# Will this change to a Trainium2 kernel pass its check?

The kernel runs 4 model parts in a row (lintf, samvit, mingru, tinystar) on the 8 cores of one Trainium2 chip. It is written with Tile and Bass and kept as a source tree under src/, which a build step joins into one file. The check builds it, runs it in the instruction-level simulator with the race detector on, and compares the outputs with a reference. The source before the change passes.

## The change

~~~diff
--- a/src/common/consts.py
+++ b/src/common/consts.py
@@ -9,6 +9,7 @@
     ("const", "flag_state", [P, 1], F32),
     ("const", "flag_k", [P, 1], F32),
     ("const", "flag_sums", [P, 1], F32),
+    ("const", "flag_normed", [P, 1], F32),
     ("const", "flag_z", [P, 1], F32),
 ]
 def make(k, s):
--- a/src/common/norm.py
+++ b/src/common/norm.py
@@ -13,11 +13,9 @@
     if who == "act":
         return s.act.activation(out, in_, ACT.Identity, bias=b, scale=g, after=after)
     return s.dve.tensor_scalar(out, in_, g, b, OP.mult, OP.add, after=after)
-def feature_norm(k, s, tag, x, xb, h, kts, width, eps, gain, shift, banks, after, idle=(0, 0, 0)):
+def squares(k, s, tag, x, xb, kts, width, shift, banks, after, idle=(0, 0, 0)):
     _, nd, n = x.shape
-    nk = len(kts)
-    sq, t, rstd = k.t[f"{tag}_sq"], k.t[f"{tag}_t"], k.t[f"{tag}_rstd"]
-    src, m = x, after[0]
+    sq, src, m = k.t[f"{tag}_sq"], x, after[0]
     if shift is not None:
         tot = bank(k, banks[0], [P, n])
         m = mm.chain(s.pe, ((tot, k.t["ones"][:], xb[:, kt, :]) for kt in kts), after=[after[1]])
@@ -29,13 +27,21 @@
     var = bank(k, banks[1], [P, n])
     m = mm.chain(s.pe, ((var, k.t["ones"][:], sq[:, kt, :]) for kt in kts), after=[m], last=[sq])
     mm.idle(k, s, idle[1], idle[2])
+    return centred, m
+def normalize(k, s, tag, x, h, kts, width, eps, gain, shift, banks, after=(None, None)):
+    _, nd, n = x.shape
+    nk = len(kts)
+    t, rstd, src = k.t[f"{tag}_t"], k.t[f"{tag}_rstd"], x if shift is None else k.t[f"{tag}_c"][:]
     for lo, hi in ((0, nd), (nd, nk)):
         if hi > lo:
-            g = s.dve.tensor_tensor(t[:, lo:hi, :], src[:, kts[lo] : kts[lo] + hi - lo, :], vectors.spread(k, gain, lo, hi, n), OP.mult, after=[centred])
-    m = inverse_root(k, s, rstd[:], var, 1.0 / width, eps, [m], last=[k.banks[banks[1]]])
+            g = s.dve.tensor_tensor(t[:, lo:hi, :], src[:, kts[lo] : kts[lo] + hi - lo, :], vectors.spread(k, gain, lo, hi, n), OP.mult, after=[after[0]])
+    m = inverse_root(k, s, rstd[:], bank(k, banks[1], [P, n]), 1.0 / width, eps, [after[1]], last=[k.banks[banks[1]]])
     out = h if shift is None else t
-    m = s.dve.tensor_tensor(out[:, 0:nk, :], t[:, 0:nk, :], spread(rstd[:], nk, n), OP.mult, after=[m, g])
+    m = s.dve.tensor_tensor(out[:, 0:nk, :], t[:, 0:nk, :], spread(rstd[:], nk, n), OP.mult, after=[g, m])
     if shift is not None:
         m = s.dve.tensor_tensor(h[:, 0:nk, :], t[:, 0:nk, :], vectors.spread(k, shift, 0, nk, n), OP.add, after=[m])
     return [m] * nk
+def feature_norm(k, s, tag, x, xb, h, kts, width, eps, gain, shift, banks, after, idle=(0, 0, 0)):
+    marks = squares(k, s, tag, x, xb, kts, width, shift, banks, after, idle)
+    return normalize(k, s, tag, x, h, kts, width, eps, gain, shift, banks, marks)
 
--- a/src/lintf/second.py
+++ b/src/lintf/second.py
@@ -18,6 +18,14 @@
     ready = norm.feature_norm(k, s, "lin", x2[:], x2b[:], k.t["lin_hn"], range(KT), WIDTH, EPS, "lintf_g_m", "lintf_b_m", b["norm"], (xf, xb), idle)
     s.holds(x2, x2b, *(k.t["lin_" + n] for n in ("sq", "c", "t", "rstd", "hn")), k.t["ones"], k.t[EPS], k.t["cols_lintf"])
     return ready
+def norm_piece(k, s, half, first):
+    b, x2, n = plan.REST[half], k.t["lin_x2"], "lin"
+    if first:
+        norm.squares(k, s, n, x2[:], k.t["lin_x2b"][:], range(KT), WIDTH, "lintf_b_m", b["norm"], (None, None))
+        s.holds(x2, k.t["lin_x2b"], k.t["lin_sq"], k.t["lin_c"], k.t["ones"], k.banks[b["norm"][1]])
+    else:
+        norm.normalize(k, s, n, x2[:], k.t["lin_hn"], range(KT), WIDTH, EPS, "lintf_g_m", "lintf_b_m", b["norm"])
+        s.holds(*(k.t["lin_" + n] for n in ("c", "t", "rstd", "hn")), k.t[EPS], k.t["cols_lintf"])
 def up(k, s, ring, ready=(None,) * KT):
     h, hid = k.t["lin_hn"], k.t["lin_hid"]
     w = mm.column_blocks([k.w["lin_up0"], k.w["lin_up1"]], 8)
--- a/src/schedule.py
+++ b/src/schedule.py
@@ -77,9 +77,9 @@
 def first_half_output(k):
     with section(k, "lin_output0") as s:
         lin_second.output(k, s, 0, None)
-def first_half_norm(k):
+def first_half_norm(k, first):
     with section(k, "lin_norm0") as s:
-        lin_second.normed(k, s, 0, None, None)
+        lin_second.norm_piece(k, s, 0, first)
 def first_half_mlp(k):
     with section(k, "lin_mlp0") as s:
         ring = Ring(*lin_plan.REST[0]["ring"])
@@ -114,45 +114,49 @@
         sam_second.up(k, s, "o")
     with section(k, "min_gain") as s:
         stats.fold_gain(k, s, vectors.columns(k, s, "mingru", 0))
+    with section(k, "tin_pair_keys") as s:
+        tin_keys.pair_keys(k, s)
     with section(k, "sam_sums") as s:
         s.raises(k.t["flag_sums"], s.act)
         sam_second.sums(k, s)
     exchange.pair_swap(k, "sums", [(k.t["sam_recv"][:], k.t["sam_send"][:])])
-    take(2, "flag_sums")
+    take(3, "flag_sums")
     with section(k, "sam_own") as s:
         sam_second.own(k, s)
     first_half_output(k)
-    with section(k, "tin_pair_keys") as s:
-        tin_keys.pair_keys(k, s)
+    first_half_norm(k, True)
     tables.use(k, "ln_exp")
 def mingru(k, take):
     with section(k, "sam_finish") as s:
-        stats.normed(k, s, sam_second.finish(k, s, 4))
+        sam_second.finish(k, s, 4)
+    exchange.all_gather(k, "x", k.t["min_x"][:], k.t["sam_y"][:, 0:4, :].rearrange(FLAT), "R p c -> S p R c")
+    with section(k, "min_stats") as s:
+        s.raises(k.t["flag_normed"], s.dve)
+        stats.normed(k, s, None)
     exchange.all_gather(k, "normed", k.t["min_h"][:], k.t["min_sh"][:].rearrange(FLAT), "R p c -> S p R c")
-    exchange.all_gather(k, "x", k.t["min_x"][:], k.t["sam_y"][:, 0:4, :].rearrange(FLAT), "R p c -> S p R c")
-    take(2, "min_h")
-    first_half_norm(k)
+    take(2, "flag_normed", pause=1.5)
+    first_half_norm(k, False)
     tables.use(k, "silu")
-    with section(k, "sam_rows") as s:
-        rows.to_rows(k, s, k.t["sam_y"], k.t["sam_rows"][:], sam_plan.ROWS)
-        s.holds(k.t["sam_y"], k.t["sam_rows"], k.t["ident"])
-    with section(k, "tin_cols") as s:
-        vectors.columns(k, s, "tinystar", 1)
     with section(k, "tin_turn") as s:
         tin_keys.turn(k, s, range(6))
+    with section(k, "tin_cols") as s:
+        vectors.columns(k, s, "tinystar", 4)
+    with section(k, "sam_rows") as s:
+        rows.to_rows(k, s, k.t["sam_y"], k.t["sam_rows"][:], sam_plan.ROWS, copy=s.dve.tensor_copy)
+        s.holds(k.t["sam_y"], k.t["sam_rows"], k.t["ident"])
     with section(k, "min_gates") as s:
         s.raises(k.t["flag_z"], s.dve)
         gates.run(k, s)
     tables.use(k, "gelu")
     exchange.all_to_all(k, "z", k.t["min_z"][:], k.t["min_zs"][:].rearrange(FLAT), "R p (S c) -> S p R c")
-    take(5, "flag_z", pause=1.5)
+    take(4, "flag_z")
     with section(k, "min_own") as s:
         own.run(k, s)
+    with section(k, "tin_pair_values") as s:
+        tin_keys.pair_values(k, s)
     first_half_mlp(k)
     outputs.send(k, "y1")
     outputs.send(k, "y0", 0)
-    with section(k, "tin_pair_values") as s:
-        tin_keys.pair_values(k, s)
     take(2)
     outputs.store(k, "y1")
     outputs.store(k, "y0")
--- a/src/setup.py
+++ b/src/setup.py
@@ -11,9 +11,10 @@
     for half in range(2):
         rows = k.ins["lintf_x"][ds(pid * 64 + half * 512, 64), :]
         k.sp.dma_start(out=k.t["lin_x"][half * 64 : half * 64 + 64, :], in_=rows)
-    take(2)
+    take(1)
+    vectors.load(k, "lintf", k.sp)
+    take(1)
     tables.use(k, "ln_exp")
-    vectors.load(k, "lintf", k.sp)
     sam_bias.load(k, k.sp)
     with section(k, "consts") as s:
         mm.idle(k, s, 18, 0, [consts.make(k, s)])
--- a/src/tinystar/keys.py
+++ b/src/tinystar/keys.py
@@ -15,18 +15,18 @@
     for name in ("q", "kn", "vn"):
         s.pool.memset(k.t["tin_" + name][:], 0.0)
     s.holds(m, *(k.t["tin_" + n] for n in ("q", "kn", "vn")))
-def pair_up(k, s, copy, name, slot):
+def pair_up(k, s, name, slot):
     main = k.w[name].rearrange("p (c a) (j e) -> p c a j e", a=2, e=64)
     dst = slot[:, 0:3840].rearrange("p (c j a e) -> p c j a e", c=PAIRS, j=MAIN, a=2)
     for a in range(2):
-        copy(dst[:, :, :, a, :], main[:, :, a])
+        s.dve.tensor_copy(dst[:, :, :, a, :], main[:, :, a])
     k.w[name + "2"], k.w[name + "2_tail"] = dst, slot[:, 3840:4608].rearrange("p (c e) -> p c e", c=PAIRS)
     s.holds(slot, k.slot_of[name])
     return k.w[name + "2_tail"]
 def pair_keys(k, s):
-    tail = pair_up(k, s, s.act.copy, "tin_k", k.slot_of["lin_wo"])
+    tail = pair_up(k, s, "tin_k", k.slot_of["lin_wo"])
     for a in (0, 64):
-        s.act.copy(tail[:, :, a : a + 64], k.w["tin_k_tail"])
+        s.dve.tensor_copy(tail[:, :, a : a + 64], k.w["tin_k_tail"])
 def turn(k, s, pairs):
     main, tail, kt, tt = k.w["tin_k2"], k.w["tin_k2_tail"], k.t["tin_kt"], k.t["tin_tt"]
     ring = Ring(*plan.TURN)
@@ -35,13 +35,13 @@
         ps = bank(k, b, [P, 6, P], BF)
         tiles = [(ps[:, j, :], main[:, c, j].rearrange("p a e -> p (a e)")) for j in range(MAIN)] + [(ps[:, MAIN, :], tail[:, c, :])]
         m = mm.transposes(s.pe, tiles, k.t["ident"][:], after=credit)
-        copy = (s.dve.tensor_copy, s.act.copy)[c % 2]
+        copy = (s.dve.tensor_copy, s.act.copy)[c % 3 == 1]
         copy(kt[:, c], ps[:, 0:MAIN], after=[m])
         ring.free(b, copy(tt[:, c], ps[:, MAIN]))
     s.holds(kt, tt, k.t["ident"], k.slot_of["lin_wo"], *(k.banks[b] for b in plan.TURN))
 def pair_values(k, s):
-    tail = pair_up(k, s, s.pool.tensor_copy, "tin_v", k.slot_of["tin_k"])
-    s.pool.memset(tail, 0.0)
+    tail = pair_up(k, s, "tin_v", k.slot_of["tin_k"])
+    m = s.dve.memset(tail, 0.0)
     for a in (0, 64):
-        s.pool.tensor_copy(tail[a : a + 64, :, a : a + 64], k.w["tin_v_tail"][a : a + 64])
+        s.dve.tensor_copy(tail[a : a + 64, :, a : a + 64], k.w["tin_v_tail"][a : a + 64], after=[m])
 
~~~

## Review

The change moves norm, key pairing, exchange and take orders. What does src/schedule.py show of the section order, of take and of the flags before the change?

~~~text
$ cat -n src/schedule.py | sed -n '1,80p'
1	from contextlib import ExitStack
2	from src import outputs, setup
3	from src.common import arena, consts, exchange, rows, tables, vectors
4	from src.common.kit import Kit
5	from src.common.ring import Ring
6	from src.common.section import section
7	from src.common.stream import Stream
8	from src.lintf import loads as lin_loads
9	from src.lintf import mix, norm_in, query, state
10	from src.lintf import plan as lin_plan
11	from src.lintf import second as lin_second
12	from src.mingru import gates, own, stats
13	from src.mingru import loads as min_loads
14	from src.mingru import plan as min_plan
15	from src.mingru import second as min_second
16	from src.samvit import attention as sam_attention
17	from src.samvit import bias as sam_bias
18	from src.samvit import loads as sam_loads
19	from src.samvit import plan as sam_plan
20	from src.samvit import project_in
21	from src.samvit import second as sam_second
22	from src.tinystar import attention as tin_attention
23	from src.tinystar import keys as tin_keys
24	from src.tinystar import loads as tin_loads
25	from src.tinystar import plan as tin_plan
26	from src.tinystar import queries
27	from src.tinystar import second as tin_second
28	SLOTS = 16
29	FLAT = "p a b -> p (a b)"
30	ORDER = [*range(16), 0, 6, 7, 8, 9, 10, 11, 12, 13, 1, 2]
31	PLANS = (consts.PLAN, vectors.PLAN, lin_plan.TENSORS, sam_plan.TENSORS, min_plan.TENSORS, tin_plan.TENSORS)
32	def run(tc, ins, outs):
33	    with ExitStack() as es:
34	        k = Kit(tc, ins, outs)
35	        es.enter_context(arena.placed(k, PLANS, SLOTS, min_plan.APART))
36	        k.gathers = outputs.gathers(k)
37	        es.enter_context(exchange.opened(k, k.gathers))
38	        es.enter_context(tc.manual_schedule())
39	        groups = [*lin_loads.loads(ins), *sam_loads.loads(ins), *min_loads.loads(ins), *tin_loads.loads(ins)]
40	        groups[14:14] = [tin_loads.past(ins, "k")]
41	        groups[17:17] = [tin_loads.past(ins, "v")]
42	        take = Stream(k, groups, ORDER).take
43	        setup.first(k, take)
44	        lintf(k, take)
45	        samvit(k, take)
46	        mingru(k, take)
47	        tinystar(k, take)
48	def lintf(k, take):
49	    with section(k, "lin_in") as s:
50	        s.raises(k.t["flag_state"], s.act, s.dve)
51	        state.run(k, s, norm_in.run(k, s, norm_in.stats(k, s)))
52	    exchange.all_gather(k, "state", k.t["lin_parts"][:], k.t["lin_part"][:].rearrange(FLAT), "R p c -> S p R c")
53	    take(7, "flag_state", pause=1.5)
54	    with section(k, "lin_q") as s:
55	        query.run(k, s)
56	    with section(k, "sam_bias_in") as s:
57	        sam_bias.prepare(k, s)
58	    vectors.load(k, "samvit", k.pool)
59	    vectors.load(k, "mingru", k.pool)
60	    setup.zeros(k)
61	    with section(k, "cols_lintf") as s:
62	        vectors.columns(k, s, "lintf", 2)
63	    k.filler = sam_bias.filler(k)
64	    with section(k, "lin_attend1") as s:
65	        x2 = lin_second.output(k, s, 1, mix.mixed(k, s, 1, mix.state(k, s)))
66	        ready = lin_second.normed(k, s, 1, *x2)
67	        tables.use(k, "gelu")
68	        ring = Ring(*lin_plan.REST[1]["ring"])
69	        sam_bias.collect(k, s, ring)
70	        lin_second.down(k, s, ring, 1, x2[0], lin_second.up(k, s, ring, ready))
71	    tables.use(k, "ln_exp")
72	    with section(k, "cols_samvit") as s:
73	        vectors.columns(k, s, "samvit", 3)
74	def first_half_mixed(k):
75	    with section(k, "lin_mixed0") as s:
76	        mix.mixed(k, s, 0)
77	def first_half_output(k):
78	    with section(k, "lin_output0") as s:
79	        lin_second.output(k, s, 0, None)
80	def first_half_norm(k):
~~~

Lines 31 to 47 show arena.placed laying out the plans with min_plan.APART, and a manual schedule with a Stream of 16 slots driven by take. What order do the remaining sections of src/schedule.py have?

~~~text
$ cat -n src/schedule.py | sed -n '80,159p'
80	def first_half_norm(k):
81	    with section(k, "lin_norm0") as s:
82	        lin_second.normed(k, s, 0, None, None)
83	def first_half_mlp(k):
84	    with section(k, "lin_mlp0") as s:
85	        ring = Ring(*lin_plan.REST[0]["ring"])
86	        marks = lin_second.up(k, s, ring)
87	        tables.use(k, "ln_exp")
88	        m = lin_second.down(k, s, ring, 0, None, marks)
89	        rows.to_rows(k, s, k.t["lin_y0"], k.t["lin_rows0"][:], lin_plan.REST[0]["rows"], [m])
90	        s.holds(k.t["lin_rows0"])
91	def samvit(k, take):
92	    with section(k, "sam_norm") as s:
93	        project_in.normed(k, s)
94	    with section(k, "sam_k") as s:
95	        s.raises(k.t["flag_k"], s.act)
96	        project_in.keys(k, s)
97	    exchange.pair_swap(k, "k", [(k.t["sam_k"][:, 1], k.t["sam_k"][:, 0])])
98	    take(7, "flag_k")
99	    with section(k, "sam_v") as s:
100	        project_in.values(k, s)
101	    exchange.pair_swap(k, "v", [(k.t["sam_v"][64:128, :], k.t["sam_v"][0:64, :])])
102	    with section(k, "sam_q") as s:
103	        project_in.queries(k, s)
104	        rows.to_rows(k, s, k.t["lin_y1"], k.t["lin_rows1"][:], lin_plan.REST[1]["rows"])
105	        s.holds(k.t["lin_rows1"], k.t["lin_y1"])
106	    outputs.send(k, "y0", 1)
107	    vectors.load(k, "tinystar", k.pool)
108	    first_half_mixed(k)
109	    with section(k, "sam_attention") as s:
110	        sam_second.attend(k, s, sam_attention.run(k, s))
111	    exchange.pair_swap(k, "hidden_in", [(k.t["sam_hp"][:], k.t["sam_ho"][:])])
112	    tables.use(k, "gelu")
113	    with section(k, "sam_up_own") as s:
114	        sam_second.up(k, s, "o")
115	    with section(k, "min_gain") as s:
116	        stats.fold_gain(k, s, vectors.columns(k, s, "mingru", 0))
117	    with section(k, "sam_sums") as s:
118	        s.raises(k.t["flag_sums"], s.act)
119	        sam_second.sums(k, s)
120	    exchange.pair_swap(k, "sums", [(k.t["sam_recv"][:], k.t["sam_send"][:])])
121	    take(2, "flag_sums")
122	    with section(k, "sam_own") as s:
123	        sam_second.own(k, s)
124	    first_half_output(k)
125	    with section(k, "tin_pair_keys") as s:
126	        tin_keys.pair_keys(k, s)
127	    tables.use(k, "ln_exp")
128	def mingru(k, take):
129	    with section(k, "sam_finish") as s:
130	        stats.normed(k, s, sam_second.finish(k, s, 4))
131	    exchange.all_gather(k, "normed", k.t["min_h"][:], k.t["min_sh"][:].rearrange(FLAT), "R p c -> S p R c")
132	    exchange.all_gather(k, "x", k.t["min_x"][:], k.t["sam_y"][:, 0:4, :].rearrange(FLAT), "R p c -> S p R c")
133	    take(2, "min_h")
134	    first_half_norm(k)
135	    tables.use(k, "silu")
136	    with section(k, "sam_rows") as s:
137	        rows.to_rows(k, s, k.t["sam_y"], k.t["sam_rows"][:], sam_plan.ROWS)
138	        s.holds(k.t["sam_y"], k.t["sam_rows"], k.t["ident"])
139	    with section(k, "tin_cols") as s:
140	        vectors.columns(k, s, "tinystar", 1)
141	    with section(k, "tin_turn") as s:
142	        tin_keys.turn(k, s, range(6))
143	    with section(k, "min_gates") as s:
144	        s.raises(k.t["flag_z"], s.dve)
145	        gates.run(k, s)
146	    tables.use(k, "gelu")
147	    exchange.all_to_all(k, "z", k.t["min_z"][:], k.t["min_zs"][:].rearrange(FLAT), "R p (S c) -> S p R c")
148	    take(5, "flag_z", pause=1.5)
149	    with section(k, "min_own") as s:
150	        own.run(k, s)
151	    first_half_mlp(k)
152	    outputs.send(k, "y1")
153	    outputs.send(k, "y0", 0)
154	    with section(k, "tin_pair_values") as s:
155	        tin_keys.pair_values(k, s)
156	    take(2)
157	    outputs.store(k, "y1")
158	    outputs.store(k, "y0")
159	    with section(k, "min_attend") as s:
~~~

How does src/common/arena.py decide which tensors share bytes?

~~~text
$ cat -n src/common/arena.py | sed -n '1,80p'
1	from contextlib import contextmanager
2	from src.common.kit import BF, F32, P
3	PRIVATE = ("const", "recv", "keys")
4	SHARED = ("even", "odd")
5	SLOT = 4608
6	def size_of(shape, dtype):
7	    n = 4 if dtype == F32 else 2
8	    for s in shape[1:]:
9	        n *= s
10	    return (n + 31) // 32 * 32
11	def layout(plans, slots):
12	    end = {r: 0 for r in PRIVATE + SHARED}
13	    spots = {}
14	    for plan in plans:
15	        at = {r: end[r] if r in PRIVATE else 0 for r in end}
16	        for region, name, shape, dtype, *over in plan:
17	            assert name not in spots, name
18	            if over:
19	                spots[name] = spots[over[0]]
20	                continue
21	            spots[name] = (region, at[region])
22	            at[region] += size_of(shape, dtype)
23	        for r in end:
24	            end[r] = max(end[r], at[r])
25	    base, total = {}, slots * SLOT * 2
26	    for r in PRIVATE + SHARED:
27	        base[r], total = total, total + end[r]
28	    return {name: base[region] + at for name, (region, at) in spots.items()}, total
29	def check_apart(plans, spots, apart):
30	    size = {name: size_of(shape, dtype) for plan in plans for _, name, shape, dtype, *_ in plan}
31	    for ones, others in apart:
32	        for a in ones:
33	            for b in others:
34	                assert spots[a] + size[a] <= spots[b] or spots[b] + size[b] <= spots[a], (a, b)
35	@contextmanager
36	def placed(k, plans, slots, apart=()):
37	    nc = k.nc
38	    spots, total = layout(plans, slots)
39	    check_apart(plans, spots, apart)
40	    with nc.sbuf_tensor("arena", [P, total // 2], BF) as arena:
41	        base = nc.lookup_mloc(arena).addr
42	        for plan in plans:
43	            for _, name, shape, dtype, *_ in plan:
44	                k.t[name] = nc.alloc_sbuf_tensor_at(name, list(shape), dtype, offset=base + spots[name])
45	        k.slots = [nc.alloc_sbuf_tensor_at(f"slot{i}", [P, SLOT], BF, offset=base + i * SLOT * 2) for i in range(slots)]
46	        k.banks = [nc.alloc_psum_tensor(f"bank{i}", [P, 512], F32) for i in range(8)]
47	        yield
48	def bank(k, i, shape, dtype=F32, base=0):
49	    n = 1
50	    for s in shape[1:]:
51	        n *= s
52	    ap = k.banks[i][:, :]
53	    if dtype == BF:
54	        ap = ap.bitcast(BF)
55	    ap = ap[base : base + shape[0], 0:n]
56	    if len(shape) == 3:
57	        ap = ap.rearrange("p (a b) -> p a b", a=shape[1])
58	    return ap
~~~

The lines showed that the shared regions even and odd restart at offset 0 for each plan, while the private regions const, recv and keys continue, and that only the listed pairs are asserted apart. The diff splits feature_norm into squares and normalize. Which regions and banks does src/lintf/plan.py give lin_sq, lin_c, lin_t, lin_rstd and REST[0] norm?

~~~text
$ cat -n src/lintf/plan.py | sed -n '1,80p'
1	from src.common.kit import BF, F32, P
2	TENSORS = [
3	    ("even", "lin_x", [P, 512], BF),
4	    ("even", "lin_st", [P, 6], F32),
5	    ("even", "lin_mv", [P, 2], F32),
6	    ("even", "lin_rs", [P, 1], F32),
7	    ("even", "lin_xn", [P, 512], BF),
8	    ("even", "lin_h", [P, 4, P], BF),
9	    ("even", "lin_min", [P, 512], F32),
10	    ("even", "lin_k", [P, 512], BF),
11	    ("even", "lin_v", [P, 4, 129], BF),
12	    ("even", "lin_part", [P, 4, 65], BF),
13	    ("recv", "lin_parts", [P, 8, 260], BF),
14	    ("even", "lin_q", [P, 4, P], BF),
15	    ("even", "lin_sbd", [P, 4, P], BF),
16	    ("even", "lin_ksum", [P, 4, 1], F32),
17	    ("even", "lin_qk", [P, 4, 64], BF),
18	    ("even", "lin_r", [P, 4, 64], F32, "lin_xn"),
19	    ("even", "lin_mix", [P, 4, 64], BF),
20	    ("even", "lin_x2", [P, 4, 64], F32),
21	    ("even", "lin_x2b", [P, 4, 64], BF, "lin_xn"),
22	    ("even", "lin_sq", [P, 4, 64], BF),
23	    ("even", "lin_c", [P, 4, 64], F32, "lin_k"),
24	    ("even", "lin_t", [P, 4, 64], F32, "lin_v"),
25	    ("even", "lin_rstd", [P, 64], F32, "lin_part"),
26	    ("even", "lin_hn", [P, 4, 64], BF),
27	    ("even", "lin_hid", [P, 16, 64], BF, "lin_min"),
28	    ("even", "lin_y0", [P, 4, 64], BF),
29	    ("even", "lin_y1", [P, 4, 64], BF),
30	    ("even", "lin_rows1", [64, 512], BF, "lin_h"),
31	]
32	TP, COLS, K, V, STATE, Q, TOTAL = (0, 1, 4, 5), 7, 2, 3, (4, 5), 6, 7
33	REST = {
34	    1: dict(den=0, num=1, out=2, norm=(3, 4), ring=(7, 5, 6), rows=0),
35	    0: dict(den=0, num=1, out=2, norm=(3, 0), ring=(1, 2, 3), rows=0),
36	}
~~~

The shared regions are reused per plan, and APART comes from the mingru plan. What regions, overlays, APART pairs and banks does src/mingru/plan.py list?

~~~text
$ cat -n src/mingru/plan.py | sed -n '1,80p'
1	from src.common.kit import BF, F32, P
2	TENSORS = [
3	    ("recv", "min_h", [P, 8, 256], BF),
4	    ("recv", "min_x", [P, 8, 256], BF),
5	    ("odd", "min_sh", [P, 4, 64], BF),
6	    ("odd", "min_srs", [P, 64], F32),
7	    ("recv", "min_z", [P, 8, 40], BF),
8	    ("odd", "min_ssq", [P, 4, 64], BF),
9	    ("even", "min_own", [P, 4, 40], BF),
10	    ("const", "min_halfb", [P, 1], F32),
11	    ("even", "min_th", [P, 320], F32),
12	    ("even", "min_feed", [P, 320], F32),
13	    ("even", "min_side", [P, 320], F32),
14	    ("even", "min_keep", [P, 320], F32),
15	    ("even", "min_shut", [P, 320], F32),
16	    ("even", "min_trail", [P, 320], F32),
17	    ("even", "min_zs", [P, 8, 40], BF),
18	    ("even", "min_x2", [P, 4, 40], F32),
19	    ("even", "min_x2b", [P, 4, 40], BF),
20	    ("even", "min_sq", [P, 4, 40], BF),
21	    ("even", "min_t", [P, 4, 40], F32),
22	    ("even", "min_rstd", [P, 40], F32),
23	    ("even", "min_hm", [P, 4, 40], BF),
24	    ("even", "min_act", [P, 12, 40], F32, "min_th"),
25	    ("even", "min_hid", [P, 12, 40], BF, "min_keep"),
26	    ("even", "min_y", [P, 4, 40], BF),
27	    ("even", "min_rows", [40, 512], BF),
28	]
29	APART = [(("lin_x2", "lin_hn", "lin_hid", "lin_y0"), ("min_own", "min_zs")), (("lin_x2", "lin_hn"), ("min_th", "min_feed", "min_side", "min_keep", "min_shut", "min_trail"))]
30	STATS = 3
31	F, U, Y = 4, 5, 6
32	OUT, NORM = 7, (None, 0)
33	GATE, UP, DOWN, ROWS = 1, 2, 3, 4
~~~

The change adds norm_piece beside normed in src/lintf/second.py and runs the norm of the first half through it in two sections. Which tensors, holds and banks do output, normed, up and down in src/lintf/second.py use before the change?

~~~text
$ cat -n src/lintf/second.py | sed -n '1,70p'
1	from src.common import gelu, mm, norm, project
2	from src.common.kit import OP, P
3	from src.lintf import plan
4	from src.lintf.config import EPS, HT, KT, N, WIDTH
5	def output(k, s, half, mixed):
6	    b = plan.REST[half]
7	    x, mix, x2, x2b = k.t["lin_x"], k.t["lin_mix"], k.t["lin_x2"], k.t["lin_x2b"]
8	    residual = lambda m: (x[:, m * P : (m + 1) * P], k.t["ident"][:, half * N : half * N + N])
9	    w = mm.column_blocks([k.w["lin_wo"]], KT)
10	    out, m = project.project(k, s, b["out"], w, lambda kt: mix[:, kt, :], KT, KT, N, "lintf_b_o", residual, ready=lambda kt: [mixed])
11	    mm.idle(k, s, half, b["norm"][0])
12	    xb, xf = project.split_sum(k, s, "lin", out, b["out"], [m])
13	    s.holds(x, mix, x2, x2b, k.t["ident"], k.t["vec_lintf"], k.slot_of["lin_wo"])
14	    return xf, xb
15	def normed(k, s, half, xf, xb):
16	    b, x2, x2b = plan.REST[half], k.t["lin_x2"], k.t["lin_x2b"]
17	    idle = (3 * half, 4 * half, b["ring"][0])
18	    ready = norm.feature_norm(k, s, "lin", x2[:], x2b[:], k.t["lin_hn"], range(KT), WIDTH, EPS, "lintf_g_m", "lintf_b_m", b["norm"], (xf, xb), idle)
19	    s.holds(x2, x2b, *(k.t["lin_" + n] for n in ("sq", "c", "t", "rstd", "hn")), k.t["ones"], k.t[EPS], k.t["cols_lintf"])
20	    return ready
21	def up(k, s, ring, ready=(None,) * KT):
22	    h, hid = k.t["lin_hn"], k.t["lin_hid"]
23	    w = mm.column_blocks([k.w["lin_up0"], k.w["lin_up1"]], 8)
24	    marks = gelu.up(k, s, ring, lambda kt: h[:, kt, :], ready, w, KT, HT, N, "lintf_b_mup", hid)
25	    s.holds(h, hid, k.t["ident"], k.t["vec_lintf"], k.slot_of["lin_up0"], k.slot_of["lin_up1"])
26	    return marks
27	def down(k, s, ring, half, xf=None, ready=(None,) * HT):
28	    hid, y = k.t["lin_hid"], k.t[f"lin_y{half}"]
29	    w = mm.row_blocks([k.w["lin_down0"], k.w["lin_down1"]], 8)
30	    for _, b, out, m in gelu.down(k, s, ring, hid, ready, w, HT, KT, N, "lintf_b_mdown"):
31	        m = ring.free(b, s.dve.tensor_tensor(y[:], out, k.t["lin_x2"][:], OP.add, after=[m, xf], last=[k.banks[b]]))
32	    s.holds(hid, y, k.t["lin_x2"], k.t["ident"], k.t["vec_lintf"], k.slot_of["lin_down0"], k.slot_of["lin_down1"])
33	    return m
~~~

The diff drops the stats.normed call from sam_finish and calls it with None in a new section. What engine orders and marks does src/samvit/second.py give in sums, own and finish, and which tensors does it hold?

~~~text
$ cat -n src/samvit/second.py | sed -n '1,80p'
1	from src.common import gelu, mm, norm, project
2	from src.common.kit import OP
3	from src.common.ring import Ring
4	from src.samvit import plan
5	from src.samvit.config import EPS, FOLD, HT, KT, N, WIDTH
6	def attend(k, s, mixed):
7	    y, mix, x2, x2b, h = (k.t[n] for n in ("lin_y1", "sam_mix", "sam_x2", "sam_x2b", "sam_ho"))
8	    residual = lambda m: (k.t["ident"][:], y[:, FOLD[m], :])
9	    w = mm.column_blocks([k.w["sam_wo"]], KT)
10	    out, m = project.project(k, s, plan.OUT, w, lambda kt: mix[:, kt, :], KT, KT, N, "samvit_b_o", residual, ready=lambda kt: [mixed])
11	    xb, xf = project.split_sum(k, s, "sam", out, plan.OUT, [m])
12	    idle = (3, 4, plan.MLP[0])
13	    norm.feature_norm(k, s, "sam", x2[:], x2b[:], h, range(KT), WIDTH, EPS, "samvit_g_m", "samvit_b_m", plan.NORM_M, (xf, xb), idle)
14	    s.holds(y, mix, x2, x2b, h, *(k.t["sam_" + n] for n in ("sq", "c", "t", "rstd")), k.slot_of["sam_wo"])
15	    s.holds(*(k.t[n] for n in ("ident", "ones", EPS, "vec_samvit", "cols_samvit")))
16	def up(k, s, who):
17	    h, hid = k.t["sam_h" + who], k.t["sam_hid" + who]
18	    w = mm.column_blocks([k.w["sam_up0"], k.w["sam_up1"]], 6)
19	    ring = Ring(*plan.UP[who])
20	    s.holds(h, hid, k.t["ident"], k.t["vec_samvit"], k.slot_of["sam_up0"], k.slot_of["sam_up1"])
21	    return gelu.up(k, s, ring, lambda kt: h[:, kt, :], [None] * KT, w, KT, HT, N, "samvit_b_up", hid, per=4)
22	def down(k, s, who, ready, bias=None):
23	    s.holds(k.t["sam_hid" + who], k.slot_of["sam_down0"], k.slot_of["sam_down1"])
24	    w = mm.row_blocks([k.w["sam_down0"], k.w["sam_down1"]], 6)
25	    return gelu.down(k, s, Ring(*plan.DOWN[who]), k.t["sam_hid" + who], ready, w, HT, KT, N, bias, parts=2)
26	def sums(k, s):
27	    for lo, b, out, m in down(k, s, "p", up(k, s, "p")):
28	        s.act.copy(k.t["sam_send"][:, lo : lo + KT // 2, :], out, after=[m], last=[k.t["sam_send"], k.banks[b]])
29	def own(k, s):
30	    for lo, b, out, m in down(k, s, "o", [None] * HT, "samvit_b_down"):
31	        at = slice(lo, lo + KT // 2)
32	        s.dve.tensor_tensor(k.t["sam_own"][:, at, :], out, k.t["sam_x2"][:, at, :], OP.add, after=[m], last=[k.banks[b]])
33	    s.holds(k.t["sam_own"], k.t["sam_x2"], k.t["ident"], k.t["vec_samvit"])
34	def finish(k, s, first):
35	    y, own, recv = k.t["sam_y"], k.t["sam_own"], k.t["sam_recv"]
36	    marks = [s.dve.tensor_tensor(y[:, at, :], own[:, at, :], recv[:, at, :], OP.add) for at in (slice(0, first), slice(first, KT))]
37	    s.holds(y, own, recv)
38	    return marks[0]
~~~

The diff now passes None as the third argument of stats.normed. What does src/mingru/stats.py do with that argument, which banks does it use and what does it hold?

~~~text
$ cat -n src/mingru/stats.py | sed -n '1,60p'
1	from src.common import mm, norm, vectors
2	from src.common.arena import bank
3	from src.common.kit import ACT, OP, P
4	from src.mingru import plan
5	from src.mingru.config import EPS, KT, WIDTH
6	def fold_gain(k, s, cols):
7	    w = k.w["min_w3"]
8	    for kt in range(KT):
9	        s.dve.tensor_scalar(w[:, kt], w[:, kt], vectors.column(k, "mingru_g_a", kt), None, OP.mult, after=[cols])
10	    s.dve.tensor_scalar(k.t["min_halfb"][:], vectors.column(k, "mingru_b_f"), 1.5, 0.5, OP.add, OP.mult)
11	    s.holds(k.slot_of["min_w3"], k.t["min_halfb"], k.t["cols_mingru"])
12	def normed(k, s, m):
13	    x, sq, rs, sh = k.t["sam_y"][:, 0:KT, :], k.t["min_ssq"], k.t["min_srs"], k.t["min_sh"]
14	    m = s.act.activation(sq[:], x, ACT.Square, after=[m])
15	    var = bank(k, plan.STATS, [P, 64])
16	    m = mm.chain(s.pe, ((var, k.t["ones"][:], sq[:, kt, :]) for kt in range(KT)), after=[m])
17	    m = norm.inverse_root(k, s, rs[:], var, 1.0 / WIDTH, EPS, [m], last=[k.banks[plan.STATS]])
18	    m = s.dve.tensor_tensor(sh[:], x, norm.spread(rs[:], KT, 64), OP.mult, after=[m])
19	    s.holds(k.t["sam_y"], sq, rs, sh, k.t["ones"], k.t[EPS])
20	    return m
~~~

The lines showed REST[0] norm on banks (3, 0), STATS on bank 3, and lin_second.output reading k.w["lin_wo"], while pair_keys, per the diff, writes the slot of lin_wo and now precedes lin_output0. Hazards: that overwrite; bank 0 across the split. Which groups does src/lintf/loads.py put lin_wo in?

~~~text
$ cat -n src/lintf/loads.py | sed -n '1,40p'
1	from src.common.stream import cols, rows
2	def loads(ins):
3	    yield [("lin_wk", cols(ins["lintf_w_k"])), ("lin_wv", cols(ins["lintf_w_v"]))]
4	    yield [("lin_wq", cols(ins["lintf_w_q"])), ("lin_wo", cols(ins["lintf_w_o"]))]
5	    for i in range(2):
6	        yield [(f"lin_up{i}", cols(ins["lintf_w_mup"], i * 1024, i * 1024 + 1024))]
7	    for i in range(2):
8	        yield [(f"lin_down{i}", rows(ins["lintf_w_mdown"], i * 8, i * 8 + 8))]
~~~

The answer is line 4: lin_wq and lin_wo share group 1, so by ORDER slot 1. Each cols piece of a 512-row weight would span 2048 columns if 512 wide, leaving lin_wo behind lin_wq, inside pair_up's 0 to 4608. Where in all of src/ is lin_wo read, written, or assigned a slot again?

~~~text
$ grep -rnE 'lin_wo|slot_of\[name\]|k\.w\[name|k\.slots|first_half_output' src
src/tinystar/keys.py:19:    main = k.w[name].rearrange("p (c a) (j e) -> p c a j e", a=2, e=64)
src/tinystar/keys.py:23:    k.w[name + "2"], k.w[name + "2_tail"] = dst, slot[:, 3840:4608].rearrange("p (c e) -> p c e", c=PAIRS)
src/tinystar/keys.py:24:    s.holds(slot, k.slot_of[name])
src/tinystar/keys.py:25:    return k.w[name + "2_tail"]
src/tinystar/keys.py:27:    tail = pair_up(k, s, s.act.copy, "tin_k", k.slot_of["lin_wo"])
src/tinystar/keys.py:41:    s.holds(kt, tt, k.t["ident"], k.slot_of["lin_wo"], *(k.banks[b] for b in plan.TURN))
src/schedule.py:77:def first_half_output(k):
src/schedule.py:124:    first_half_output(k)
src/common/arena.py:45:        k.slots = [nc.alloc_sbuf_tensor_at(f"slot{i}", [P, SLOT], BF, offset=base + i * SLOT * 2) for i in range(slots)]
src/common/stream.py:28:        slot, at, n, done = k.slots[i], 0, 0, {}
src/common/stream.py:36:                k.w[name], k.slot_of[name] = view, slot
src/lintf/loads.py:4:    yield [("lin_wq", cols(ins["lintf_w_q"])), ("lin_wo", cols(ins["lintf_w_o"]))]
src/lintf/second.py:9:    w = mm.column_blocks([k.w["lin_wo"]], KT)
src/lintf/second.py:13:    s.holds(x, mix, x2, x2b, k.t["ident"], k.t["vec_lintf"], k.slot_of["lin_wo"])
~~~

The list answers it: lines 24 to 27 of src/tinystar/keys.py fix pair_keys on the slot of lin_wo, and src/lintf/second.py line 9 is the reader, called from src/schedule.py line 124. What columns do the pair_up copies in src/tinystar/keys.py write, and what do turn and pair_values touch?

~~~text
$ cat -n src/tinystar/keys.py | sed -n '1,48p'
1	from src.common import mm
2	from src.common.arena import bank
3	from src.common.kit import BF, OP, P
4	from src.common.ring import Ring
5	from src.tinystar import plan
6	from src.tinystar.config import FAR, MAIN, PAIRS
7	def masks(k, s):
8	    m = k.t["tin_masks"]
9	    view = m[:].rearrange("p i (c a h) -> p i c a h", c=PAIRS, a=2)
10	    z = s.pool.memset(m[:], 0.0)
11	    s.pool.memset(view[0:64, 0, :, 1, :], FAR, after=[z])
12	    s.pool.memset(view[64:128, 0, :, 0, :], FAR)
13	    by_seq = m[:, 1].rearrange("p (b h) -> p b h", h=12)
14	    s.pool.affine_select(by_seq, by_seq, [[-1, 12], [0, 12]], OP.is_equal, FAR, base=0, channel_multiplier=1)
15	    for name in ("q", "kn", "vn"):
16	        s.pool.memset(k.t["tin_" + name][:], 0.0)
17	    s.holds(m, *(k.t["tin_" + n] for n in ("q", "kn", "vn")))
18	def pair_up(k, s, copy, name, slot):
19	    main = k.w[name].rearrange("p (c a) (j e) -> p c a j e", a=2, e=64)
20	    dst = slot[:, 0:3840].rearrange("p (c j a e) -> p c j a e", c=PAIRS, j=MAIN, a=2)
21	    for a in range(2):
22	        copy(dst[:, :, :, a, :], main[:, :, a])
23	    k.w[name + "2"], k.w[name + "2_tail"] = dst, slot[:, 3840:4608].rearrange("p (c e) -> p c e", c=PAIRS)
24	    s.holds(slot, k.slot_of[name])
25	    return k.w[name + "2_tail"]
26	def pair_keys(k, s):
27	    tail = pair_up(k, s, s.act.copy, "tin_k", k.slot_of["lin_wo"])
28	    for a in (0, 64):
29	        s.act.copy(tail[:, :, a : a + 64], k.w["tin_k_tail"])
30	def turn(k, s, pairs):
31	    main, tail, kt, tt = k.w["tin_k2"], k.w["tin_k2_tail"], k.t["tin_kt"], k.t["tin_tt"]
32	    ring = Ring(*plan.TURN)
33	    for c in pairs:
34	        b, credit = ring.take()
35	        ps = bank(k, b, [P, 6, P], BF)
36	        tiles = [(ps[:, j, :], main[:, c, j].rearrange("p a e -> p (a e)")) for j in range(MAIN)] + [(ps[:, MAIN, :], tail[:, c, :])]
37	        m = mm.transposes(s.pe, tiles, k.t["ident"][:], after=credit)
38	        copy = (s.dve.tensor_copy, s.act.copy)[c % 2]
39	        copy(kt[:, c], ps[:, 0:MAIN], after=[m])
40	        ring.free(b, copy(tt[:, c], ps[:, MAIN]))
41	    s.holds(kt, tt, k.t["ident"], k.slot_of["lin_wo"], *(k.banks[b] for b in plan.TURN))
42	def pair_values(k, s):
43	    tail = pair_up(k, s, s.pool.tensor_copy, "tin_v", k.slot_of["tin_k"])
44	    s.pool.memset(tail, 0.0)
45	    for a in (0, 64):
46	        s.pool.tensor_copy(tail[a : a + 64, :, a : a + 64], k.w["tin_v_tail"][a : a + 64])
~~~

Lines 20 to 24 show pair_up filling slot columns 0 to 3840, and lines 27 to 29 fill the tail from 3840 to 4608, so the whole slot. The handling of the lin_wo operand in the product decides whether its overwritten columns reach the result. How does project in src/common/project.py use w, and does it read any saved copy?

~~~text
$ cat -n src/common/project.py | sed -n '1,40p'
1	from src.common import mm, vectors
2	from src.common.arena import bank
3	from src.common.kit import P
4	def project(k, s, b, w, x, kts, mts, n, bias, residual=None, ready=None, late=False):
5	    out = bank(k, b, [P, mts, n])
6	    mms = [vectors.bias_mm(k, out[:, m, :], bias, m, n) for m in range(mts)]
7	    rest = [(out[:, m, :], *residual(m)) for m in range(mts)] if residual else []
8	    product = list(mm.features(lambda m: out[:, m, :], w, x, range(kts), range(mts), ready))
9	    return out, mm.chain(s.pe, mms + (product + rest if late else rest + product))
10	def split_sum(k, s, tag, out, b, after):
11	    m = s.act.copy(k.t[f"{tag}_x2b"][:], out, after=after)
12	    return m, s.dve.tensor_copy(k.t[f"{tag}_x2"][:], out, after=[m], last=[k.banks[b]])
~~~

The lines showed project reading w directly in its product. The open question for the check: do the pair_keys copies over lin_wo reach the lintf output as wrong values?

## Verdict

1. The change moves tin_pair_keys from after lin_output0 to before sam_sums. Previously the written order (src/schedule.py 124 to 126) let lin_output0 read lin_wo first.
2. src/tinystar/keys.py 27 passes the slot of lin_wo as destination; lines 20 to 29 fill columns 0 to 3840 and 3840 to 4608, which is SLOT (src/common/arena.py 5). lin_wo lies in that slot behind lin_wq (src/lintf/loads.py 4).
3. lin_output0 takes k.w["lin_wo"] (src/lintf/second.py 9), and src/common/project.py 8 reads it directly. The grep for lin_wo over src/ shows one load. ORDER reuses slot 1 with the 26th load, in the last take(2).
4. Both sections hold the slot (keys.py 24, second.py 13), so Tile likely orders the copies before the products: no race, but rearranged tin_k multiplies lin_mix. lin_x2 and then y0 are wrong.
5. Bank 0 holds the variance across the split; min_stats uses bank 3 (src/mingru/plan.py 30) and finish uses no bank, so it survives.
6. The lin_wo overwrite weighs most.

Forecast: wrong values.

## The check

~~~text
tile_stack_lintf_samvit_mingru_tinystar.py: 50 modules, 1580 lines
Relative error of output 0 in the simulator: 2.198e+00
Relative error of output 1 in the simulator: 3.557e-03
Relative error of output 2 in the simulator: 4.698e-03
Relative error of output 3 in the simulator: 5.228e-03
E   AssertionError: relative error 2.198399e+00 > 2e-2 in output 0
E   assert 2.1983989822888037 < 0.02
1 failed
~~~

## Finding the cause

The check answered that output 0 alone fails, at relative error 2.198, while outputs 1 to 3 stay below 6e-3, which agrees with a damaged first lintf half. Where do tin_pair_keys, lin_output0 and the norm pieces stand in the changed src/schedule.py?

~~~text
$ cat -n src/schedule.py | sed -n '108,165p'
108	    first_half_mixed(k)
109	    with section(k, "sam_attention") as s:
110	        sam_second.attend(k, s, sam_attention.run(k, s))
111	    exchange.pair_swap(k, "hidden_in", [(k.t["sam_hp"][:], k.t["sam_ho"][:])])
112	    tables.use(k, "gelu")
113	    with section(k, "sam_up_own") as s:
114	        sam_second.up(k, s, "o")
115	    with section(k, "min_gain") as s:
116	        stats.fold_gain(k, s, vectors.columns(k, s, "mingru", 0))
117	    with section(k, "tin_pair_keys") as s:
118	        tin_keys.pair_keys(k, s)
119	    with section(k, "sam_sums") as s:
120	        s.raises(k.t["flag_sums"], s.act)
121	        sam_second.sums(k, s)
122	    exchange.pair_swap(k, "sums", [(k.t["sam_recv"][:], k.t["sam_send"][:])])
123	    take(3, "flag_sums")
124	    with section(k, "sam_own") as s:
125	        sam_second.own(k, s)
126	    first_half_output(k)
127	    first_half_norm(k, True)
128	    tables.use(k, "ln_exp")
129	def mingru(k, take):
130	    with section(k, "sam_finish") as s:
131	        sam_second.finish(k, s, 4)
132	    exchange.all_gather(k, "x", k.t["min_x"][:], k.t["sam_y"][:, 0:4, :].rearrange(FLAT), "R p c -> S p R c")
133	    with section(k, "min_stats") as s:
134	        s.raises(k.t["flag_normed"], s.dve)
135	        stats.normed(k, s, None)
136	    exchange.all_gather(k, "normed", k.t["min_h"][:], k.t["min_sh"][:].rearrange(FLAT), "R p c -> S p R c")
137	    take(2, "flag_normed", pause=1.5)
138	    first_half_norm(k, False)
139	    tables.use(k, "silu")
140	    with section(k, "tin_turn") as s:
141	        tin_keys.turn(k, s, range(6))
142	    with section(k, "tin_cols") as s:
143	        vectors.columns(k, s, "tinystar", 4)
144	    with section(k, "sam_rows") as s:
145	        rows.to_rows(k, s, k.t["sam_y"], k.t["sam_rows"][:], sam_plan.ROWS, copy=s.dve.tensor_copy)
146	        s.holds(k.t["sam_y"], k.t["sam_rows"], k.t["ident"])
147	    with section(k, "min_gates") as s:
148	        s.raises(k.t["flag_z"], s.dve)
149	        gates.run(k, s)
150	    tables.use(k, "gelu")
151	    exchange.all_to_all(k, "z", k.t["min_z"][:], k.t["min_zs"][:].rearrange(FLAT), "R p (S c) -> S p R c")
152	    take(4, "flag_z")
153	    with section(k, "min_own") as s:
154	        own.run(k, s)
155	    with section(k, "tin_pair_values") as s:
156	        tin_keys.pair_values(k, s)
157	    first_half_mlp(k)
158	    outputs.send(k, "y1")
159	    outputs.send(k, "y0", 0)
160	    take(2)
161	    outputs.store(k, "y1")
162	    outputs.store(k, "y0")
163	    with section(k, "min_attend") as s:
164	        min_second.attend(k, s)
165	    with section(k, "min_mlp") as s:
~~~

The lines answered that tin_pair_keys stands at lines 117 and 118 and the reader lin_output0 at line 126, with lin_norm0 directly below. The patch moves the two lines under line 126. The open question for the check: does output 0 return under 2e-2 once the slot is read before it is refilled?

The message names output 0 alone, at relative error 2.198. The change moved the tin_pair_keys section from behind first_half_output to lines 117 and 118 of src/schedule.py, before its call at line 126. pair_keys passes k.slot_of["lin_wo"] to pair_up (src/tinystar/keys.py), which fills columns 0 to 3840 with the keys, and pair_keys itself fills 3840 to 4608 with their tail, so the slot that lin_wo and lin_wq share is replaced. lin_output0 then multiplies lin_mix by k.w["lin_wo"] (src/lintf/second.py line 9), which now holds key bytes. The wrong lin_x2 goes into the norm and MLP of the first lintf half and into lin_y0. The check reported no race.

~~~diff
--- a/src/schedule.py
+++ b/src/schedule.py
@@ -114,8 +114,6 @@
         sam_second.up(k, s, "o")
     with section(k, "min_gain") as s:
         stats.fold_gain(k, s, vectors.columns(k, s, "mingru", 0))
-    with section(k, "tin_pair_keys") as s:
-        tin_keys.pair_keys(k, s)
     with section(k, "sam_sums") as s:
         s.raises(k.t["flag_sums"], s.act)
         sam_second.sums(k, s)
@@ -124,6 +122,8 @@
     with section(k, "sam_own") as s:
         sam_second.own(k, s)
     first_half_output(k)
+    with section(k, "tin_pair_keys") as s:
+        tin_keys.pair_keys(k, s)
     first_half_norm(k, True)
     tables.use(k, "ln_exp")
 def mingru(k, take):
~~~

The check likely passes: lin_output0 reads lin_wo before pair_keys refills the slot, so output 0 should fall to an error of the order of the other three outputs, below 2e-2. The split norm, the swapped gathers and the vector-engine copies stay as the change set them.

~~~text
tile_stack_lintf_samvit_mingru_tinystar.py: 50 modules, 1580 lines
Relative error of output 0 in the simulator: 2.576e-03
Relative error of output 1 in the simulator: 3.557e-03
Relative error of output 2 in the simulator: 4.698e-03
Relative error of output 3 in the simulator: 5.228e-03
1 passed
~~~

The fix was run again with one part left out at a time (lines of the changed kernel):
- src/schedule.py:117: needed; without it: E   AssertionError: relative error 2.198399e+00 > 2e-2 in output 0
- src/schedule.py:127: needed; without it: E   KeyError: 'tin_k2'

## Why

The change put the section tin_pair_keys ahead of first_half_output in src/schedule.py. pair_keys in src/tinystar/keys.py, with pair_up, writes columns 0 to 4608 of k.slot_of["lin_wo"], the slot that lin_wq and lin_wo share. lin_output0 then multiplied lin_mix by k.w["lin_wo"] (src/lintf/second.py line 9), which lies in that overwritten slot. Output 0 came out at relative error 2.198, while outputs 1 to 3 stayed below 6e-3. Moving only this section behind first_half_output brought output 0 to 2.576e-03 and the check passed; with the early section also left in place, 2.198 came back. In these runs a refill of the lin_wo slot ahead of lin_output0 gave a wrong output 0, and the check passed with the refill only behind it, as in the source before the change.

Read before the verdict: src/schedule.py:1-80, src/schedule.py:80-159, src/common/arena.py:1-80, src/lintf/plan.py:1-80, src/mingru/plan.py:1-80, src/lintf/second.py:1-70, src/samvit/second.py:1-80, src/mingru/stats.py:1-60, src/lintf/loads.py:1-40, src/tinystar/keys.py:1-48, src/common/project.py:1-40.
